# Will this change to a Trainium2 kernel pass its check?

The kernel runs 3 model parts in a row (dcn, ernie, nllbd) on the 8 cores of one Trainium2 chip. It is written with Tile and Bass and kept as a source tree under src/, which a build step joins into one file. The check builds it, runs it in the instruction-level simulator with the race detector on, and compares the outputs with a reference. The source before the change passes.

## The change

~~~diff
--- a/src/dcn/plan.py
+++ b/src/dcn/plan.py
@@ -37,6 +37,6 @@
     *(Buf(f"dcn.x2T{n}", (P, 4, P), "dcn.cross1", "dcn.cross1") for n in range(2)),
     *(Buf(f"dcn.xn{n}", (P, 512), "dcn.out", "dcn.out", F32) for n in range(2)),
     Buf("dcn.junk", (P, 512), "dcn.out", "dcn.out"),
-    Buf("dcn.y", (P, 1024), "dcn.out", "ernie.out0"),
+    Buf("dcn.y", (P, 1024), "dcn.out", "tail3"),
 ]
 
--- a/src/ernie/out.py
+++ b/src/ernie/out.py
@@ -1,4 +1,5 @@
 from src.common.matmul import accumulate
+from src.common.order import mark
 from src.common.shapes import BF16, F32, P
 def block(k, ex, b):
     nc, parts, mid, rows = k.nc, k.arena[f"ernie.d_all{b}"], k.arena[f"ernie.mid{b}"], k.arena[f"ernie.y{b}"]
@@ -7,7 +8,8 @@
     yT = k.tmp([P, 8, 2, 16], BF16, "yT")
     for odd in range(2):
         pick = lambda ap: ap.rearrange("p (c t two) -> p c t two", c=8, two=2)[:, :, :, odd]
-        nc.vector.tensor_add(yT[:, :, odd, :], pick(acc[:]), pick(mid[:]))
+        inst = nc.vector.tensor_add(yT[:, :, odd, :], pick(acc[:]), pick(mid[:]))
+    mark(k, f"out{b}", inst)
     yield
     ps = k.arena.bank("tp", [32, 8, P], BF16)
     for c in range(8):
--- a/src/ernie/plan.py
+++ b/src/ernie/plan.py
@@ -2,44 +2,48 @@
 from src.common.shapes import F32, P
 from src.common.stream import Load
 from src.ernie.config import BLOCKS, TOKENS
+START = ("nllbd.memory", "ernie.attn1", "tail1")
+ATTN = ("ernie.attn0", "ernie.attn1", "tail2")
+MIXED = ("ernie.attn0", "tail1", "tail2")
+MID = ("ernie.attn1", "tail2", "tail2")
+FFN = ("ernie.ffn0", "tail2", "tail3")
+OUT = ("ernie.ffn0", "tail3", "tail3")
 COLUMNS = [("ernie_g_a", 8), ("ernie_g_m", 8)]
 ROWS = []
 LOADS = [
-    Load("ernie.w_q", "ernie_w_q", (P, 8, 256), "dcn.cross1", "ernie.ffn0", after="c1"),
-    Load("ernie.w_k", "ernie_w_k", (P, 8, P), "dcn.cross1", "ernie.ffn0", after="c1"),
-    Load("ernie.w_v", "ernie_w_v", (P, 8, P), "dcn.cross1", "ernie.ffn0", after="c1"),
-    Load("ernie.w_o", "ernie_w_o", (P, 2, 1024), "dcn.cross1", "ernie.attn2", after="c1"),
-    Load("ernie.w_gate", "ernie_w_gate", (P, 8, 384), "ernie.attn0", "ernie.ffn2", after="qkv0"),
-    Load("ernie.w_up", "ernie_w_up", (P, 8, 384), "ernie.attn0", "ernie.ffn2", after="qkv0"),
-    Load("ernie.w_down", "ernie_w_down", (P, 3, 1024), "ernie.attn0", "ernie.ffn2", after="qkv0"),
+    Load("ernie.w_q", "ernie_w_q", (P, 8, 256), "dcn.cross1", "tail1", after="c1"),
+    Load("ernie.w_k", "ernie_w_k", (P, 8, P), "dcn.cross1", "tail1", after="c1"),
+    Load("ernie.w_v", "ernie_w_v", (P, 8, P), "dcn.cross1", "tail1", after="c1"),
+    Load("ernie.w_o", "ernie_w_o", (P, 2, 1024), "dcn.cross1", "tail2", after="c1"),
+    Load("ernie.w_gate", "ernie_w_gate", (P, 8, 384), "ernie.attn0", "tail3", after="qkv0"),
+    Load("ernie.w_up", "ernie_w_up", (P, 8, 384), "ernie.attn0", "tail3", after="qkv0"),
+    Load("ernie.w_down", "ernie_w_down", (P, 3, 1024), "ernie.attn0", "tail3", after="qkv0"),
 ]
-LAST = "ernie.out2"
-WOVEN = ("nllbd.memory", "ernie.attn0", "ernie.ffn0")
 BUFFERS = [b for load in LOADS for b in load.buffers()] + [
     Buf("ernie.angles", (P, 2, 6, 64), "start", "dcn.deep2"),
     *(Buf(f"ernie.angles{i}", (P, 6, 64, 2), "dcn.deep2", "dcn.deep2") for i in range(2)),
-    Buf("ernie.cos", (P, TOKENS), "dcn.deep2", "ernie.ffn0"),
-    Buf("ernie.sin", (P, TOKENS), "dcn.deep2", "ernie.ffn0"),
-    Buf("ernie.x", (P, 8, P), "dcn.hand", "ernie.mid2"),
-    Buf("ernie.kT", (P, TOKENS), "ernie.attn0", "ernie.attn2"),
-    Buf("ernie.v", (P, 6, P), "ernie.attn0", "ernie.attn2"),
+    Buf("ernie.cos", (P, TOKENS), "dcn.deep2", "tail1"),
+    Buf("ernie.sin", (P, TOKENS), "dcn.deep2", "tail1"),
+    Buf("ernie.x", (P, 8, P), "dcn.hand", "tail2"),
+    Buf("ernie.kT", (P, TOKENS), "nllbd.memory", "tail2"),
+    Buf("ernie.v", (P, 6, P), "nllbd.memory", "tail2"),
 ]
 for b in range(BLOCKS):
     BUFFERS += [
-        Buf(f"ernie.raw{b}", (P, 4, 256), WOVEN[b], WOVEN[b] if b == 2 else f"ernie.attn{b}"),
-        Buf(f"ernie.q{b}", (P, 2, 256), WOVEN[b], f"ernie.attn{b}"),
-        Buf(f"ernie.mix{b}", (P, 2, 256), f"ernie.attn{b}", f"ernie.attn{b}"),
-        *(Buf(f"ernie.probs{b}{h}", (P, 256 * b + 256), f"ernie.attn{b}", f"ernie.attn{b}") for h in range(2)),
-        *(Buf(f"ernie.probsT{b}{l}", (P, 2 * b + 2, 2, P), f"ernie.attn{b}", f"ernie.attn{b}") for l in range(2)),
-        Buf(f"ernie.in{b}", (P, 256), "dcn.hand", "ernie.ffn0"),
-        Buf(f"ernie.in_all{b}", (P, 8, 256), "dcn.hand", f"ernie.attn{b}"),
-        Buf(f"ernie.o_send{b}", (P, 8, 256), f"ernie.attn{b}", LAST if b else "ernie.ffn0"),
-        Buf(f"ernie.o_all{b}", (P, 8, 256), "dcn.hand", f"ernie.mid{b}"),
-        Buf(f"ernie.mid{b}", (P, 256), f"ernie.mid{b}", f"ernie.out{b}", F32),
-        Buf(f"ernie.h{b}", (P, 256), f"ernie.mid{b}", LAST),
-        Buf(f"ernie.h_all{b}", (P, 8, 256), "dcn.hand", f"ernie.ffn{b}"),
-        Buf(f"ernie.d_send{b}", (P, 8, 256), f"ernie.ffn{b}", LAST),
-        Buf(f"ernie.d_all{b}", (P, 8, 256), "dcn.hand", f"ernie.out{b}"),
-        Buf(f"ernie.y{b}", (32, 1024), f"ernie.out{b}", LAST),
+        Buf(f"ernie.in{b}", (P, 256), "dcn.hand", "tail1"),
+        Buf(f"ernie.in_all{b}", (P, 8, 256), "dcn.hand", START[b]),
+        Buf(f"ernie.raw{b}", (P, 4, 256), START[b], START[b]),
+        Buf(f"ernie.q{b}", (P, 2, 256), START[b], MIXED[b]),
+        *(Buf(f"ernie.probs{b}{h}", (P, 256 * b + 256), ATTN[b], MIXED[b]) for h in range(2)),
+        *(Buf(f"ernie.probsT{b}{l}", (P, 2 * b + 2, 2, P), ATTN[b], MIXED[b]) for l in range(2)),
+        Buf(f"ernie.mix{b}", (P, 2, 256), ATTN[b], MIXED[b]),
+        Buf(f"ernie.o_send{b}", (P, 8, 256), MIXED[b], FFN[b]),
+        Buf(f"ernie.o_all{b}", (P, 8, 256), "dcn.hand", MID[b]),
+        Buf(f"ernie.mid{b}", (P, 256), MID[b], OUT[b], F32),
+        Buf(f"ernie.h{b}", (P, 256), MID[b], "tail1" if b == 0 else "tail3"),
+        Buf(f"ernie.h_all{b}", (P, 8, 256), "dcn.hand", FFN[b]),
+        Buf(f"ernie.d_send{b}", (P, 8, 256), FFN[b], "tail2" if b == 0 else "tail3"),
+        Buf(f"ernie.d_all{b}", (P, 8, 256), "dcn.hand", OUT[b]),
+        Buf(f"ernie.y{b}", (32, 1024), OUT[b], "tail2" if b == 0 else "tail3"),
     ]
 
--- a/src/main.py
+++ b/src/main.py
@@ -19,7 +19,7 @@
 def tile_stack_dcn_ernie_nllbd_kernel(tc, ins, outs):
     last = ORDER[-1][-1]
     bufs = BUFFERS + consts.buffers(last)
-    bufs += Vectors.buffers("early", "start", "dcn.x", last) + Vectors.buffers("late", "ernie.attn1", "ernie.attn1", last)
+    bufs += Vectors.buffers("early", "start", "dcn.x", last) + Vectors.buffers("late", "ernie.attn1", "ernie.ffn0", last)
     with (
         tc.sbuf_pool(name="arena", bufs=1) as sbuf,
         tc.sbuf_pool(name="work", bufs=2) as work,
--- a/src/nllbd/flow.py
+++ b/src/nllbd/flow.py
@@ -1,18 +1,12 @@
 from src.nllbd import attn_out, cross_attn, ffn, out, self_attn
-def layer(k, ex, at):
-    at("nllbd.self")
+def layer(k, ex):
     yield from self_attn.mix(k, ex)
     yield
-    at("nllbd.self_out")
     yield from attn_out.add(k, ex, "o", "nllbd.mix_all", "nllbd.x", "nllbd.x1")
-    at("nllbd.cross")
     yield from cross_attn.mix(k, ex)
     yield
-    at("nllbd.cross_out")
     yield from attn_out.add(k, ex, "co", "nllbd.cmix_all", "nllbd.x1", "nllbd.x2")
-    at("nllbd.ffn")
     yield from ffn.partial(k, ex)
     yield
-    at("nllbd.out")
     yield from out.output(k, ex)
 
--- a/src/nllbd/plan.py
+++ b/src/nllbd/plan.py
@@ -8,38 +8,38 @@
 EARLY_COLUMNS = [("nllbd_b_ck", 1)]
 EARLY_ROWS = [[("nllbd_b_cv", 0)]]
 LOADS = [
-    Load("nllbd.mem", "nllbd_mem", (P, 3, 1024), "ernie.attn0", "ernie.attn0", after="qkv0"),
-    Load("nllbd.w_ck", "nllbd_w_ck", (P, 8, P), "ernie.attn0", "ernie.attn1", after="qkv0"),
-    Load("nllbd.w_cv", "nllbd_w_cv", (P, 8, P), "ernie.attn0", "ernie.attn1", after="qkv0"),
-    Load("nllbd.w_q", "nllbd_w_q", (P, 8, P), "ernie.attn0", "nllbd.self", after="qkv0"),
-    Load("nllbd.w_k", "nllbd_w_k", (P, 8, P), "ernie.attn0", "nllbd.self", after="qkv0"),
-    Load("nllbd.w_v", "nllbd_w_v", (P, 8, P), "ernie.attn0", "nllbd.self", after="qkv0"),
-    Load("nllbd.w_o", "nllbd_w_o", (P, 8, P), "ernie.attn0", "nllbd.self_out", after="qkv0"),
-    Load("nllbd.w_cq", "nllbd_w_cq", (P, 8, P), "ernie.attn0", "nllbd.cross", after="qkv0"),
-    Load("nllbd.w_co", "nllbd_w_co", (P, 8, P), "ernie.attn0", "nllbd.cross_out", after="qkv0"),
-    Load("nllbd.w_up", "nllbd_w_up", (P, 8, 512), "ernie.ffn0", "nllbd.ffn", after="ffn0"),
-    Load("nllbd.w_down", "nllbd_w_down", (P, 4, 1024), "ernie.ffn0", "nllbd.ffn", after="ffn0"),
+    Load("nllbd.mem", "nllbd_mem", (P, 3, 1024), "ernie.attn0", "ernie.ffn0", after="qkv0"),
+    Load("nllbd.w_ck", "nllbd_w_ck", (P, 8, P), "ernie.attn0", "ernie.ffn0", after="qkv0"),
+    Load("nllbd.w_cv", "nllbd_w_cv", (P, 8, P), "ernie.attn0", "ernie.ffn0", after="qkv0"),
+    Load("nllbd.w_q", "nllbd_w_q", (P, 8, P), "ernie.attn0", "tail2", after="qkv0"),
+    Load("nllbd.w_k", "nllbd_w_k", (P, 8, P), "ernie.attn0", "tail2", after="qkv0"),
+    Load("nllbd.w_v", "nllbd_w_v", (P, 8, P), "ernie.attn0", "tail2", after="qkv0"),
+    Load("nllbd.w_o", "nllbd_w_o", (P, 8, P), "ernie.attn0", "tail2", after="qkv0"),
+    Load("nllbd.w_cq", "nllbd_w_cq", (P, 8, P), "ernie.attn0", "tail3", after="qkv0"),
+    Load("nllbd.w_co", "nllbd_w_co", (P, 8, P), "ernie.attn0", "tail3", after="qkv0"),
+    Load("nllbd.w_up", "nllbd_w_up", (P, 8, 512), "ernie.out0", "tail3", after="out0"),
+    Load("nllbd.w_down", "nllbd_w_down", (P, 4, 1024), "ernie.out0", "tail3", after="out0"),
 ]
 BUFFERS = [b for load in LOADS for b in load.buffers()] + [
-    Buf("nllbd.memT", (P, 8, MEMORY), "nllbd.memory", "ernie.attn1"),
-    Buf("nllbd.kcT", (P, MEMORY), "nllbd.memory", "nllbd.cross"),
-    Buf("nllbd.vc", (P, 3, P), "nllbd.memory", "nllbd.cross"),
-    Buf("nllbd.x", (P, 1024), "dcn.hand", "nllbd.self_out"),
-    Buf("nllbd.q", (P, 2, N), "nllbd.memory", "nllbd.cross"),
-    Buf("nllbd.mix", (P, N), "nllbd.self", "nllbd.self_out"),
-    Buf("nllbd.mix_all", (P, 8, N), "dcn.hand", "nllbd.self_out"),
-    Buf("nllbd.o", (N, P), "nllbd.self_out", "nllbd.self_out"),
-    Buf("nllbd.o_all", (N, 8, P), "dcn.hand", "nllbd.self_out"),
-    Buf("nllbd.x1", (N, 1024), "nllbd.self_out", "nllbd.cross_out", F32),
-    Buf("nllbd.cmix", (P, N), "nllbd.cross", "nllbd.cross_out"),
-    Buf("nllbd.cmix_all", (P, 8, N), "dcn.hand", "nllbd.cross_out"),
-    Buf("nllbd.co", (N, P), "nllbd.cross_out", "nllbd.cross_out"),
-    Buf("nllbd.co_all", (N, 8, P), "dcn.hand", "nllbd.cross_out"),
-    Buf("nllbd.x2", (N, 1024), "nllbd.cross_out", "nllbd.out", F32),
-    Buf("nllbd.part", (N, 8, P), "nllbd.ffn", "nllbd.out"),
-    Buf("nllbd.part_all", (N, 8, P), "dcn.hand", "nllbd.out"),
-    Buf("nllbd.sum", (N, P), "nllbd.out", "nllbd.out", F32),
-    Buf("nllbd.sum_all", (N, 8, P), "dcn.hand", "nllbd.out", F32),
-    Buf("nllbd.y", (N, 1024), "nllbd.out", "nllbd.out"),
+    Buf("nllbd.memT", (P, 8, MEMORY), "ernie.attn1", "ernie.ffn0"),
+    Buf("nllbd.kcT", (P, MEMORY), "ernie.attn1", "tail3"),
+    Buf("nllbd.vc", (P, 3, P), "ernie.attn1", "tail3"),
+    Buf("nllbd.x", (P, 1024), "dcn.hand", "tail2"),
+    Buf("nllbd.q", (P, 2, N), "tail1", "tail3"),
+    Buf("nllbd.mix", (P, N), "tail1", "tail3"),
+    Buf("nllbd.mix_all", (P, 8, N), "dcn.hand", "tail2"),
+    Buf("nllbd.o", (N, P), "tail1", "tail3"),
+    Buf("nllbd.o_all", (N, 8, P), "dcn.hand", "tail2"),
+    Buf("nllbd.x1", (N, 1024), "tail1", "tail3", F32),
+    Buf("nllbd.cmix", (P, N), "tail2", "tail3"),
+    Buf("nllbd.cmix_all", (P, 8, N), "dcn.hand", "tail3"),
+    Buf("nllbd.co", (N, P), "tail2", "tail3"),
+    Buf("nllbd.co_all", (N, 8, P), "dcn.hand", "tail3"),
+    Buf("nllbd.x2", (N, 1024), "tail2", "tail3", F32),
+    Buf("nllbd.part", (N, 8, P), "tail3", "tail3"),
+    Buf("nllbd.part_all", (N, 8, P), "dcn.hand", "tail3"),
+    Buf("nllbd.sum", (N, P), "tail3", "tail3", F32),
+    Buf("nllbd.sum_all", (N, 8, P), "dcn.hand", "tail3", F32),
+    Buf("nllbd.y", (N, 1024), "tail3", "tail3"),
 ]
 
--- a/src/schedule.py
+++ b/src/schedule.py
@@ -11,10 +11,8 @@
 from src.nllbd import flow as nllbd
 from src.nllbd import memory
 ORDER = [
-    ("start", "dcn.x"), ("dcn.deep1",), ("dcn.deep2",), ("dcn.cross1",), ("dcn.out",), ("dcn.hand",), ("nllbd.memory",), ("ernie.attn0",),
-    ("ernie.attn1", "ernie.mid0"), ("ernie.ffn0", "ernie.mid1"),
-    ("ernie.attn2", "ernie.out0", "ernie.ffn1", "ernie.mid2", "ernie.out1", "ernie.ffn2", "ernie.out2", "nllbd.self", "nllbd.self_out",
-     "nllbd.cross", "nllbd.cross_out", "nllbd.ffn", "nllbd.out"),
+    ("start", "dcn.x"), ("dcn.deep1",), ("dcn.deep2",), ("dcn.cross1",), ("dcn.out",), ("dcn.hand",), ("nllbd.memory",),
+    ("ernie.attn0",), ("ernie.attn1",), ("ernie.ffn0", "ernie.out0"), ("tail1",), ("tail2",), ("tail3",),
 ]
 def _start(k):
     k.nc.scalar.preload_act_table_set("natural_log_exp_and_others")
@@ -66,23 +64,23 @@
         )
         _second_block(k, ex, w)
         _third_block(k, ex, w)
-        w.add(n=nllbd.layer(k, ex, at))
-        w.play("am am am aq aq A O")
+        w.add(n=nllbd.layer(k, ex))
+        w.play("A O")
         at("ernie.attn1")
         k.late.load(k.nc.sync)
-        w.play("q Q b m b M x b X b B T")
+        w.play("qq m xX Q mm bb f")
+        at("ernie.ffn0")
+        k.late.turn()
+        w.play("ff F M bbb pP")
+        at("ernie.out0")
         hand.gather(k, ex, 0)
-        k.late.turn()
-        w.play("f")
-        at("ernie.ffn0")
-        w.play("ff r fffF rr R y Y")
+        w.play("B T n rr n rr n R n cc n y n Y c n cc n C gg n")
         hand.gather(k, ex, 1)
-        w.play("pP")
+        w.play("u n u n U n gg n gg n zG n Z")
         hand.gather(k, ex, 2)
-        at("ernie.out0")
-        w.play("cc n g n c n n c n c n gg C n uu U g n g n n g n n G n Z n")
+        w.play("v n vv n v n s vv SV n")
         hand.gather(k, ex, 3)
-        w.play("s S n vv n v n v n vv V n h H N")
+        w.play("hH N")
         w.finish()
 def _second_block(k, ex, w):
     w.add(
~~~

## Review

The diff changes the w.play letters in src/schedule.py, moves hand.gather(k, ex, 0) and retimes many buffers. Which streams do the letters name, where do the phases begin and what does at() do in the old schedule?

~~~text
$ cat -n src/schedule.py | sed -n '1,80p'
1	from src.common import consts
2	from src.common.exchange import opened
3	from src.common.fibers import Weave, run
4	from src.common.shapes import BF16
5	from src.dcn import cross, deep, hand
6	from src.dcn import out as dcn_out
7	from src.dcn import x as dcn_x
8	from src.ernie import attention, attn_out, ffn, mid, qkv, rope
9	from src.ernie import out as ernie_out
10	from src.ernie.config import BLOCKS
11	from src.nllbd import flow as nllbd
12	from src.nllbd import memory
13	ORDER = [
14	    ("start", "dcn.x"), ("dcn.deep1",), ("dcn.deep2",), ("dcn.cross1",), ("dcn.out",), ("dcn.hand",), ("nllbd.memory",), ("ernie.attn0",),
15	    ("ernie.attn1", "ernie.mid0"), ("ernie.ffn0", "ernie.mid1"),
16	    ("ernie.attn2", "ernie.out0", "ernie.ffn1", "ernie.mid2", "ernie.out1", "ernie.ffn2", "ernie.out2", "nllbd.self", "nllbd.self_out",
17	     "nllbd.cross", "nllbd.cross_out", "nllbd.ffn", "nllbd.out"),
18	]
19	def _start(k):
20	    k.nc.scalar.preload_act_table_set("natural_log_exp_and_others")
21	    k.stream.advance("start")
22	    dcn_x.load_die(k)
23	    k.vec.load(k.nc.scalar)
24	    rope.load(k)
25	    k.stream.advance("dcn.x")
26	    consts.build(k)
27	    dcn_x.load_own(k)
28	def _dcn(k, at):
29	    received = [k.arena[f"dcn.{n}"][:] for n in ("z_all", "part_all0", "part_all1")]
30	    with opened(k, len(received), received, dies_only=True) as ex:
31	        dcn_x.turn_die(k)
32	        k.vec.turn()
33	        cross.first(k, ex)
34	        at("dcn.deep1")
35	        deep.first(k)
36	        dcn_x.turn_own(k)
37	        deep.second(k, ex)
38	        rope.tables(k)
39	        cross.begin(k)
40	        dcn_out.gain(k)
41	        run(cross.second(k))
42	        at("dcn.cross1")
43	        for half in range(2):
44	            deep.reduce(k, half)
45	        return dcn_out.output(k, cross.third(k))
46	def _received(k):
47	    names = ["nllbd.x"] + [f"nllbd.{n}_all" for n in ("mix", "o", "cmix", "co", "part", "sum")]
48	    names += [f"ernie.{n}_all{b}" for n in ("in", "o", "h", "d") for b in range(BLOCKS)]
49	    return [k.arena[n][:] for n in names] + [t[:, :] for t in (*k.y0_all, *k.y1_all)]
50	def _layers(k, at, ss):
51	    k.y0_all = [k.nc.dram_tensor(f"y0_all{j}", [256, 1024], BF16) for j in range(hand.PIECES)]
52	    k.y1_all = [k.nc.dram_tensor(f"y1_all{b}", [256, 1024], BF16) for b in range(BLOCKS)]
53	    at("dcn.hand")
54	    with opened(k, len(_received(k)), _received(k)) as ex:
55	        hand.send(k, ex, ss)
56	        at("nllbd.memory")
57	        run(qkv.block(k, 0))
58	        at("ernie.attn0")
59	        w = Weave(
60	            m=memory.keys_values(k),
61	            a=attention.block(k, 0),
62	            o=attn_out.block(k, ex, 0),
63	            x=mid.block(k, ex, 0),
64	            f=ffn.block(k, ex, 0),
65	            p=ernie_out.block(k, ex, 0),
66	        )
67	        _second_block(k, ex, w)
68	        _third_block(k, ex, w)
69	        w.add(n=nllbd.layer(k, ex, at))
70	        w.play("am am am aq aq A O")
71	        at("ernie.attn1")
72	        k.late.load(k.nc.sync)
73	        w.play("q Q b m b M x b X b B T")
74	        hand.gather(k, ex, 0)
75	        k.late.turn()
76	        w.play("f")
77	        at("ernie.ffn0")
78	        w.play("ff r fffF rr R y Y")
79	        hand.gather(k, ex, 1)
80	        w.play("pP")
~~~

The read showed the letters m, a, o, x, f, p, n and at() passed in as an argument; its definition was not in those lines. The diff never calls at() for tail1, tail2 or tail3. What are the remaining letters, and what does at() do?

~~~text
$ cat -n src/schedule.py | sed -n '80,150p'
80	        w.play("pP")
81	        hand.gather(k, ex, 2)
82	        at("ernie.out0")
83	        w.play("cc n g n c n n c n c n gg C n uu U g n g n n g n n G n Z n")
84	        hand.gather(k, ex, 3)
85	        w.play("s S n vv n v n v n vv V n h H N")
86	        w.finish()
87	def _second_block(k, ex, w):
88	    w.add(
89	        q=qkv.block(k, 1),
90	        b=attention.block(k, 1),
91	        t=attn_out.block(k, ex, 1),
92	        y=mid.block(k, ex, 1),
93	        g=ffn.block(k, ex, 1),
94	        s=ernie_out.block(k, ex, 1),
95	    )
96	def _third_block(k, ex, w):
97	    w.add(
98	        r=qkv.block(k, 2),
99	        c=attention.block(k, 2),
100	        u=attn_out.block(k, ex, 2),
101	        z=mid.block(k, ex, 2),
102	        v=ffn.block(k, ex, 2),
103	        h=ernie_out.block(k, ex, 2),
104	    )
105	def run_all(k):
106	    at = lambda stage: k.stream.advance(stage)
107	    with k.tc.manual_schedule():
108	        _start(k)
109	        _layers(k, at, _dcn(k, at))
~~~

The diff moves hand.gather(k, ex, 0), whose call stands at line 74 of src/schedule.py, behind ernie.out0. What does gather read, and from which tiles?

~~~text
$ cat -n src/dcn/hand.py | sed -n '1,60p'
1	from src.common.matmul import turn_chunks
2	from src.common.norms import inverse_root
3	from src.common.shapes import ALU, F32, P
4	from src.common.store import store_rows
5	from src.ernie.config import BLOCKS, EPS
6	PIECES = 4
7	def send(k, ex, ss):
8	    nc, y, scale = k.nc, k.arena["dcn.y"], k.tmp([P, 1], F32, "rstd")
9	    inverse_root(k, scale[:], ss[:, :1], 1.0 / 1024, EPS)
10	    hn = k.arena["dcn.normed"]
11	    nc.vector.tensor_scalar(out=hn[:], in0=y[:], scalar1=scale[:], scalar2=None, op0=ALU.mult)
12	    ps = turn_chunks(k, hn, P, 8)
13	    gain = k.vec.column("ernie_g_a").unsqueeze(2).to_broadcast([P, 8, 32])
14	    for b in range(BLOCKS):
15	        at = slice(32 * (b + 1), 32 * (b + 2))
16	        h = k.arena[f"ernie.in{b}"]
17	        nc.vector.tensor_mul(h[:].rearrange("p (c t) -> p c t", c=8), ps[:, :, at], gain)
18	        ex.gather(k.arena[f"ernie.in_all{b}"][:], h[:])
19	    ps = turn_chunks(k, y, P, 8)
20	    nc.scalar.copy(k.arena["ernie.x"][:], ps[:])
21	def gather(k, ex, j):
22	    ex.gather(k.y0_all[j][:, :], k.arena["dcn.y"][32 * j : 32 * (j + 1), :], "R q f -> S (R q) f")
23	    store_rows(k, k.outs[0], k.y0_all[j], j)
~~~

The letters are now mapped at lines 87-104, at() is k.stream.advance (line 106), and gather (src/dcn/hand.py lines 21-23) sends dcn.y with ex.gather and then stores y0_all. Where do advance, mark, after, the fibers and the arena allocation stand in the tree?

~~~text
$ grep -rnE 'def |^class |mark\(|after=|ORDER' src/common
src/common/fibers.py:1:class Weave:
src/common/fibers.py:2:    def __init__(self, **fibers):
src/common/fibers.py:4:    def add(self, **fibers):
src/common/fibers.py:7:    def play(self, pattern):
src/common/fibers.py:16:    def finish(self):
src/common/fibers.py:19:def run(*fibers):
src/common/arena.py:15:class Buf:
src/common/arena.py:22:    def size(self):
src/common/arena.py:24:def _slack(placed, lo, hi, first, last):
src/common/arena.py:33:def _place(bufs, at, limit, rest):
src/common/arena.py:46:def solve(bufs, order, limit=ARENA_BYTES, rounds=60):
src/common/arena.py:57:class Arena:
src/common/arena.py:58:    def __init__(self, sbuf, psum, bufs, order):
src/common/arena.py:63:    def __getitem__(self, name):
src/common/arena.py:68:    def bank(self, ring, shape, dtype):
src/common/stream.py:6:class Load:
src/common/stream.py:15:    def buffers(self):
src/common/stream.py:18:class Weight:
src/common/stream.py:19:    def __init__(self, k, load):
src/common/stream.py:22:    def __getitem__(self, at):
src/common/stream.py:25:class Stream:
src/common/stream.py:26:    def __init__(self, k, loads):
src/common/stream.py:29:    def weight(self, name):
src/common/stream.py:31:    def advance(self, stage):
src/common/stream.py:35:    def _issue(self, load):
src/common/order.py:3:def mark(k, name, inst):
src/common/order.py:5:def wait_for(k, section, name):
src/common/project.py:3:def opened(k, rows, biases):
src/common/project.py:9:def project(k, xT, w, rows, chunks, biases):
src/common/evac.py:1:def copy(k, dst, src):
src/common/consts.py:6:def buffers(last):
src/common/consts.py:16:def build(k):
src/common/vectors.py:4:class Vectors:
src/common/vectors.py:5:    def __init__(self, k, name, columns, rows):
src/common/vectors.py:16:    def buffers(name, first, turned, last):
src/common/vectors.py:22:    def load(self, queue):
src/common/vectors.py:35:    def turn(self):
src/common/vectors.py:40:    def column(self, name):
src/common/vectors.py:43:    def row_term(self, names, lo, hi):
src/common/matmul.py:2:def accumulate(k, out, pairs):
(63 lines in all)
~~~

The gather at src/dcn/hand.py lines 21-23 goes through ex.gather, and the exchange is opened from src.common.exchange. Which semaphores do the sends and receives count on?

~~~text
$ cat -n src/common/exchange.py | sed -n '1,75p'
1	from contextlib import contextmanager
2	import concourse.bass as bass
3	from concourse import mybir
4	from concourse.replica_groups import get_cc_xor_peer_info
5	from src.common.shapes import GROUP
6	GATHER = "R p f -> S p R f"
7	SCATTER = "R p S f -> S p R f"
8	DIE = 4
9	MASKS = (0x000F, 0x00F0, 0x0F00, 0xF000)
10	ARMS = 256
11	LATEST = 4
12	class Exchange:
13	    def __init__(self, k, cc):
14	        self.k, self.cc, self.free, self.reading = k, cc, list(cc.sems), []
15	    def _semaphores(self):
16	        self.settle(LATEST)
17	        return self.free.pop(0), self.free.pop(0)
18	    def settle(self, keep=0):
19	        while len(self.reading) > keep:
20	            sem, inc, src = self.reading.pop(0)
21	            self.cc.wait_inc(sem, inc, acquire_for_writing=[src], block_collective=True)
22	    def _send(self, dst, src, **how):
23	        sem, read = self._semaphores()
24	        inc = self.cc.remote_dma_broadcast_einops(dst, src, remote_sem=sem, local_sem=read, **how)
25	        self.reading.append((read, self.k.nc.gpsimd.remote_dma_broadcast_local_sem_inc, src))
26	        self.cc.wait_inc(sem, inc, acquire=[dst])
27	    def gather(self, dst, src, pattern=GATHER, **sizes):
28	        self._send(dst, src, repeat=pattern, **({"sizes": sizes} if sizes else {}))
29	    def scatter(self, dst, src, pattern=SCATTER, **sizes):
30	        self._send(dst, src, rearrange=pattern, **({"sizes": sizes} if sizes else {}))
31	    def _to_die(self, dst, part, src):
32	        sem, read = self._semaphores()
33	        for arm in self.k.tc.SwitchCoreId([mybir.EngineType.Pool], n=ARMS):
34	            me, transfers = arm.logical % DIE, []
35	            for mate in range(DIE):
36	                peer = get_cc_xor_peer_info(arm.logical, me ^ mate, node_id_4=arm.node_id_4)
37	                to = bass.Dst(dst[:, me, :], rid=peer.peer_routing_id, pnc=peer.peer_pid, write_sem=sem.sem)
38	                transfers.append(bass.RemoteDMATransfer(dma_engine_mask=MASKS[mate], src=part(mate), dst=to))
39	            self.cc.remote_dma_fused(transfers, local_sem=read)
40	        self.reading.append((read, 16, src[:]))
41	        self.cc.wait_inc(sem, 16, acquire=[dst[:]])
42	    def die_scatter(self, dst, src):
43	        self._to_die(dst, lambda mate: src[:, mate, :], src)
44	    def die_gather(self, dst, src):
45	        self._to_die(dst, lambda mate: src[:], src)
46	@contextmanager
47	def opened(k, transfers, outs, dies_only=False):
48	    with k.tc.collective(replica_groups=GROUP, sems=2 * transfers, shared_outs=outs, alternate_barrier_sems=dies_only) as cc:
49	        ex = Exchange(k, cc)
50	        yield ex
51	        ex.settle()
~~~

Exchange settles down to 4 pending sends before each new one (LATEST = 4, line 11; lines 16 and 18-21), so a source is claimed for writing when a later send pops it, or at the close (line 51). Does the arena, found in src/common/arena.py by the grep, free a source before that, and how does it treat shared bytes and phase groups?

~~~text
$ cat -n src/common/arena.py | sed -n '1,78p'
1	from dataclasses import dataclass
2	from src.common.shapes import BANK, BF16, nbytes
3	ARENA_BYTES = 176 * 1024
4	RESTS = (4, 3, 2, 1, 0)
5	RINGS = {
6	    "acc": (0, 1, 2, 3),
7	    "rows": (4, 5, 0, 1),
8	    "score": (0, 1, 2, 3),
9	    "wide": (0, 2),
10	    "dense": (4, 5),
11	    "tp": (6, 7),
12	    "aux": (6, 7),
13	}
14	@dataclass(frozen=True)
15	class Buf:
16	    name: str
17	    shape: tuple
18	    first: str
19	    last: str
20	    dtype: object = BF16
21	    @property
22	    def size(self):
23	        return -(-nbytes(self.shape, self.dtype) // 32) * 32
24	def _slack(placed, lo, hi, first, last):
25	    slack = 99
26	    for o, size, f, l in placed:
27	        if o < hi and lo < o + size:
28	            gap = max(first - l, f - last)
29	            if gap <= 0:
30	                return None
31	            slack = min(slack, gap)
32	    return slack
33	def _place(bufs, at, limit, rest):
34	    placed, out = [], {}
35	    for b in bufs:
36	        first, last = at[b.first], at[b.last]
37	        assert first <= last, b
38	        spots = []
39	        for o in sorted({0} | {o + size for o, size, _, _ in placed}):
40	            slack = _slack(placed, o, o + b.size, first, last)
41	            if slack is not None:
42	                spots.append((o + b.size > limit, -min(slack, rest), o))
43	        out[b.name] = min(spots)[2]
44	        placed.append((out[b.name], b.size, first, last))
45	    return out, max(bufs, key=lambda b: out[b.name] + b.size)
46	def solve(bufs, order, limit=ARENA_BYTES, rounds=60):
47	    at = {s: i for i, stages in enumerate(order) for s in stages}
48	    for rest in RESTS:
49	        todo = sorted(bufs, key=lambda b: (-b.size, at[b.first], b.name))
50	        for _ in range(rounds):
51	            out, top = _place(todo, at, limit, rest)
52	            if out[top.name] + top.size <= limit:
53	                return out
54	            todo.remove(top)
55	            todo.insert(0, top)
56	    raise AssertionError(f"the arena is too small: {top.name} ends at {out[top.name] + top.size}")
57	class Arena:
58	    def __init__(self, sbuf, psum, bufs, order):
59	        self.sbuf, self.psum = sbuf, psum
60	        self.bufs = {b.name: b for b in bufs}
61	        self.offsets = solve(bufs, order)
62	        self.tiles, self.turn = {}, {}
63	    def __getitem__(self, name):
64	        if name not in self.tiles:
65	            b = self.bufs[name]
66	            self.tiles[name] = self.sbuf.tile(list(b.shape), b.dtype, offset=self.offsets[name], name=name.replace(".", "_"))
67	        return self.tiles[name]
68	    def bank(self, ring, shape, dtype):
69	        i = self.turn[ring] = self.turn.get(ring, -1) + 1
70	        starts = RINGS[ring]
71	        return self.psum.tile(list(shape), dtype, offset=starts[i % len(starts)] * BANK, name=f"{ring}{i}")
~~~

Sources are settled late and the schedule plays letters one by one, so the position of each send among the yields decides. In which file and between which yields does each fiber send, mark or wait?

~~~text
$ grep -rnE 'yield|ex\.(gather|scatter)|mark\(|wait_for\(|^def |islower|isupper|lower\(|next\(|self\.fibers' src/ernie
src/ernie/rope.py:3:def load(k):
src/ernie/rope.py:6:def tables(k):
src/ernie/rope.py:12:def turn(k, out, raw, ps, b):
src/ernie/mid.py:5:def block(k, ex, b):
src/ernie/mid.py:18:    yield
src/ernie/mid.py:24:    ex.gather(k.arena[f"ernie.h_all{b}"][:], hT[:])
src/ernie/attention.py:6:def _scores(k, q, l, tile):
src/ernie/attention.py:15:def _turned(k, out, probs, total, tile, head):
src/ernie/attention.py:23:def block(k, b):
src/ernie/attention.py:41:    yield
src/ernie/attention.py:43:    yield
src/ernie/attention.py:45:    yield
src/ernie/attention.py:47:    yield
src/ernie/attention.py:49:    yield
src/ernie/ffn.py:6:def _silu(k, gate):
src/ernie/ffn.py:15:def block(k, ex, b):
src/ernie/ffn.py:25:    mark(k, f"ffn{b}", k.last)
src/ernie/ffn.py:26:    yield
src/ernie/ffn.py:30:    yield
src/ernie/ffn.py:34:    yield
src/ernie/ffn.py:43:            yield
src/ernie/ffn.py:44:    ex.scatter(k.arena[f"ernie.d_all{b}"][:], send[:])
src/ernie/attn_out.py:4:def block(k, ex, b):
src/ernie/attn_out.py:15:            yield
src/ernie/attn_out.py:16:    ex.scatter(k.arena[f"ernie.o_all{b}"][:], send[:])
src/ernie/qkv.py:6:def block(k, b):
src/ernie/qkv.py:17:        mark(k, f"qkv{b}", inst)
src/ernie/qkv.py:18:        yield
src/ernie/qkv.py:23:        yield
src/ernie/out.py:3:def block(k, ex, b):
src/ernie/out.py:11:    yield
src/ernie/out.py:17:        ex.gather(k.arena["nllbd.x"][:], rows[16:32, :], "R (l i) f -> S (l R i) f", l=2, i=8)
src/ernie/out.py:18:    ex.gather(k.y1_all[b][:, :], rows[:], "R q f -> S (R q) f")
src/ernie/out.py:20:def _store(k, b):
~~~

Arena (lines 24-32) lets tiles share bytes only when their ORDER intervals do not overlap, so tail1, tail2 and tail3 hold only if the played letters respect them; RINGS (lines 5-13) share banks. Where does the n fiber of src/nllbd, together with m, yield, send, take banks and open arena tiles?

~~~text
$ grep -rnE 'yield|bank\(|tmp\(|ex\.(gather|scatter)|^def |^    nc.*arena|= .*arena\[|opened\(|project\(|turn_chunks' src/nllbd
src/nllbd/cross_attn.py:5:def mix(k, ex):
src/nllbd/cross_attn.py:6:    hT = k.tmp([P, 8, ROWS], BF16, "turned")
src/nllbd/cross_attn.py:7:    yield from norm.turned(k, hT, k.arena["nllbd.x1"], "c")
src/nllbd/cross_attn.py:8:    yield
src/nllbd/cross_attn.py:10:    yield
src/nllbd/cross_attn.py:11:    vc = k.arena["nllbd.vc"]
src/nllbd/cross_attn.py:12:    yield from attend(k, k.arena["nllbd.cmix"], k.arena["nllbd.kcT"][:], [vc[:, r, :] for r in range(3)], P, causal=False)
src/nllbd/cross_attn.py:13:    ex.gather(k.arena["nllbd.cmix_all"][:], k.arena["nllbd.cmix"][:])
src/nllbd/norm.py:1:from src.common.matmul import accumulate, turn_chunks
src/nllbd/norm.py:5:def turned(k, hT, x, which):
src/nllbd/norm.py:7:    xn = k.tmp([ROWS, 1024], BF16, "row16")
src/nllbd/norm.py:9:    yield
src/nllbd/norm.py:12:        ps = turn_chunks(k, xn[:, 512 * half : 512 * (half + 1)], ROWS, 4)
src/nllbd/norm.py:20:def queries(k, hT, weight, bias):
src/nllbd/norm.py:22:    acc = k.arena.bank("aux", [P, ROWS], F32)
src/nllbd/norm.py:25:    heads = k.arena["heads"][:].unsqueeze(2).to_broadcast([P, 2, ROWS])
src/nllbd/flow.py:2:def layer(k, ex, at):
src/nllbd/flow.py:4:    yield from self_attn.mix(k, ex)
src/nllbd/flow.py:5:    yield
src/nllbd/flow.py:7:    yield from attn_out.add(k, ex, "o", "nllbd.mix_all", "nllbd.x", "nllbd.x1")
src/nllbd/flow.py:9:    yield from cross_attn.mix(k, ex)
src/nllbd/flow.py:10:    yield
src/nllbd/flow.py:12:    yield from attn_out.add(k, ex, "co", "nllbd.cmix_all", "nllbd.x1", "nllbd.x2")
src/nllbd/flow.py:14:    yield from ffn.partial(k, ex)
src/nllbd/flow.py:15:    yield
src/nllbd/flow.py:17:    yield from out.output(k, ex)
src/nllbd/memory.py:2:from src.common.matmul import accumulate, turn_chunks
src/nllbd/memory.py:5:def keys_values(k):
src/nllbd/memory.py:6:    mem, memT, wk, wv = k.weight("nllbd.mem"), k.arena["nllbd.memT"], k.weight("nllbd.w_ck"), k.weight("nllbd.w_cv")
src/nllbd/memory.py:8:        ps = turn_chunks(k, mem[:, b, :], P, 8)
src/nllbd/memory.py:10:        yield
src/nllbd/memory.py:11:    acc = k.arena.bank("dense", [P, MEMORY], F32)
src/nllbd/memory.py:14:    yield
src/nllbd/memory.py:15:    acc = k.arena.bank("dense", [P, 3, P], F32)
src/nllbd/self_attn.py:7:def mix(k, ex):
src/nllbd/self_attn.py:9:    hT = k.tmp([P, 8, ROWS], BF16, "turned")
src/nllbd/self_attn.py:10:    yield from norm.turned(k, hT, k.arena["nllbd.x"][:ROWS, :], "a")
src/nllbd/self_attn.py:11:    yield
src/nllbd/self_attn.py:13:    acc = k.arena.bank("aux", [P, ROWS], F32)
src/nllbd/self_attn.py:15:    kT = k.tmp([P, ROWS], BF16, "keys")
(77 lines in all)
~~~

The f, g and v fibers come from src/ernie/ffn.py, which by the grep yields at lines 26, 30, 34 and 43, and the diff lets g and v interleave with others. Which PSUM banks and tmp tiles stay live across these yields, and when is d_send opened?

~~~text
$ cat -n src/ernie/ffn.py | sed -n '1,45p'
1	from src.common.evac import copy
2	from src.common.matmul import accumulate
3	from src.common.order import mark
4	from src.common.shapes import ACT, ALU, BF16, F32, P
5	LOWEST = -44.0
6	def _silu(k, gate):
7	    nc, n = k.nc, gate.shape[1]
8	    g, e, out = (k.tmp([P, n], t, name) for t, name in ((F32, f"gate{n}"), (F32, f"exp{n}"), (BF16, f"silu{n}")))
9	    k.last = nc.vector.tensor_scalar(out=g[:], in0=gate, scalar1=LOWEST, scalar2=None, op0=ALU.max)
10	    nc.scalar.activation(e[:], g[:], ACT.Exp, scale=-1.0)
11	    nc.scalar.activation(e[:], e[:], ACT.Ln, bias=1.0)
12	    nc.scalar.activation(e[:], e[:], ACT.Exp, scale=-1.0)
13	    nc.vector.tensor_mul(out[:], g[:], e[:])
14	    return out
15	def block(k, ex, b):
16	    h, send = k.arena[f"ernie.h_all{b}"], k.arena[f"ernie.d_send{b}"]
17	    wg, wu, wd = (k.weight(f"ernie.w_{n}") for n in ("gate", "up", "down"))
18	    hid = [k.tmp([P, 256], BF16, f"hidden{j}") for j in range(3)]
19	    def products(*parts):
20	        acc = k.arena.bank("dense", [P, 2, 8, 32], F32)
21	        for i, (w, j) in enumerate(parts):
22	            accumulate(k, acc[:, i], [(w[:, c, P * j : P * (j + 1)], h[:, :, 32 * c : 32 * (c + 1)]) for c in range(8)])
23	        return acc[:].rearrange("p i s t -> p (i s t)")
24	    s01 = _silu(k, products((wg, 0), (wg, 1)))
25	    mark(k, f"ffn{b}", k.last)
26	    yield
27	    acc = products((wg, 2), (wu, 0))
28	    s2 = _silu(k, acc[:, :256])
29	    k.nc.vector.tensor_mul(hid[0][:], acc[:, 256:], s01[:, :256])
30	    yield
31	    acc = products((wu, 1), (wu, 2))
32	    k.nc.vector.tensor_mul(hid[1][:], acc[:, :256], s01[:, 256:])
33	    k.nc.vector.tensor_mul(hid[2][:], acc[:, 256:], s2[:])
34	    yield
35	    out = send[:].rearrange("p s (m t) -> p m s t", m=8)
36	    for m in range(0, 8, 2):
37	        acc = k.arena.bank("dense", [P, 2, 8, 32], F32)
38	        for j in range(2):
39	            flat = acc[:, j].rearrange("p s t -> p (s t)")
40	            accumulate(k, flat, [(wd[:, i, P * (m + j) : P * (m + j + 1)], hid[i][:]) for i in range(3)])
41	        copy(k, out[:, m : m + 2], acc[:])
42	        if m < 6:
43	            yield
44	    ex.scatter(k.arena[f"ernie.d_all{b}"][:], send[:])
~~~

ffn keeps hid, s01 and s2 over yields but no bank, and opens d_send in its first step, so d_send2 (tail3) opens at the first v. Is the n fiber past the reads of its tail2 tiles by then, and is nllbd.part (tail3) opened only after Z? The loops and yields of src/nllbd should give the step count.

~~~text
$ grep -rnE '^ +yield|^ +for |"nllbd\.part"|^def (add|partial|output|attend)' src/nllbd
src/nllbd/cross_attn.py:7:    yield from norm.turned(k, hT, k.arena["nllbd.x1"], "c")
src/nllbd/cross_attn.py:8:    yield
src/nllbd/cross_attn.py:10:    yield
src/nllbd/cross_attn.py:12:    yield from attend(k, k.arena["nllbd.cmix"], k.arena["nllbd.kcT"][:], [vc[:, r, :] for r in range(3)], P, causal=False)
src/nllbd/norm.py:9:    yield
src/nllbd/norm.py:11:    for half in range(2):
src/nllbd/norm.py:13:        for i in range(4):
src/nllbd/flow.py:4:    yield from self_attn.mix(k, ex)
src/nllbd/flow.py:5:    yield
src/nllbd/flow.py:7:    yield from attn_out.add(k, ex, "o", "nllbd.mix_all", "nllbd.x", "nllbd.x1")
src/nllbd/flow.py:9:    yield from cross_attn.mix(k, ex)
src/nllbd/flow.py:10:    yield
src/nllbd/flow.py:12:    yield from attn_out.add(k, ex, "co", "nllbd.cmix_all", "nllbd.x1", "nllbd.x2")
src/nllbd/flow.py:14:    yield from ffn.partial(k, ex)
src/nllbd/flow.py:15:    yield
src/nllbd/flow.py:17:    yield from out.output(k, ex)
src/nllbd/plan.py:39:    Buf("nllbd.part", (N, 8, P), "nllbd.ffn", "nllbd.out"),
src/nllbd/memory.py:7:    for b in range(3):
src/nllbd/memory.py:10:        yield
src/nllbd/memory.py:14:    yield
src/nllbd/memory.py:16:    for b in range(3):
src/nllbd/self_attn.py:10:    yield from norm.turned(k, hT, k.arena["nllbd.x"][:ROWS, :], "a")
src/nllbd/self_attn.py:11:    yield
src/nllbd/self_attn.py:22:    yield
src/nllbd/self_attn.py:23:    yield from attend(k, k.arena["nllbd.mix"], kT[:], [v[:]], ROWS, causal=True)
src/nllbd/ffn.py:7:def partial(k, ex):
src/nllbd/ffn.py:10:    yield from norm.turned(k, hT, k.arena["nllbd.x2"], "m")
src/nllbd/ffn.py:11:    yield
src/nllbd/ffn.py:13:    for pair in (0, 2):
src/nllbd/ffn.py:15:        for j in range(2):
src/nllbd/ffn.py:17:        for j in range(2):
src/nllbd/ffn.py:19:    yield
src/nllbd/ffn.py:20:    out = k.arena["nllbd.part"]
src/nllbd/ffn.py:21:    for n, at in enumerate(HALVES):
src/nllbd/attn_out.py:4:def add(k, ex, name, mixed, x, out):
src/nllbd/attn_out.py:11:    yield
src/nllbd/attend.py:6:def attend(k, out, kT, values, tile, causal):
src/nllbd/attend.py:11:    for h in range(HEADS):
src/nllbd/attend.py:19:    yield
src/nllbd/attend.py:20:    for h, (probs, total) in enumerate(heads):
(45 lines in all)
~~~

Banks rotate by ring and share numbers (RINGS, src/common/arena.py lines 5-13), while the grep of src/ernie gave yields, sends, marks and function definitions. Which banks and tmp tiles are taken before a yield in attention, qkv, mid and attn_out?

~~~text
$ grep -rnE '^ +(yield|for )|bank\(|tmp\(|opened\(|project\(|turn_chunks\(' src/ernie
src/ernie/rope.py:4:    for i, name in enumerate(("ernie_cos", "ernie_sin")):
src/ernie/rope.py:7:    for i, name in enumerate(("ernie.cos", "ernie.sin")):
src/ernie/rope.py:10:        ps = turn_chunks(k, both[:].rearrange("p b i two -> p (b i two)"), P, 6)
src/ernie/rope.py:17:    from_raw, from_ps = k.tmp([P, n, 256], BF16, "rope_a"), k.tmp([P, n, 256], BF16, "rope_b")
src/ernie/mid.py:9:    acc = k.arena.bank("aux", [P, 8, 32], F32)
src/ernie/mid.py:12:    sq = k.tmp([P, 256], BF16, "square")
src/ernie/mid.py:15:    gained = k.tmp([P, 8, 32], F32, "normed")
src/ernie/mid.py:18:    yield
src/ernie/mid.py:19:    ss = k.arena.bank("aux", [P, 32], F32)
src/ernie/mid.py:21:    scale = k.tmp([P, 32], F32, "scale32")
src/ernie/attention.py:8:    s = k.arena.bank("wide", [P, 1024], F32) if n > 512 else k.arena.bank("score", [P, 512], F32)
src/ernie/attention.py:9:    for lo in range(0, n, 512):
src/ernie/attention.py:17:    for r0 in range(0, tile + 1, 4):
src/ernie/attention.py:19:        ps = k.arena.bank("tp", [P, n, P], F32)
src/ernie/attention.py:20:        for r in range(n):
src/ernie/attention.py:28:        for head in range(HEADS):
src/ernie/attention.py:34:        for head, (probs, total) in enumerate(heads):
src/ernie/attention.py:37:        acc = k.arena.bank("aux", [P, HEADS, P], F32)
src/ernie/attention.py:41:    yield
src/ernie/attention.py:43:    yield
src/ernie/attention.py:45:    yield
src/ernie/attention.py:47:    yield
src/ernie/attention.py:49:    yield
src/ernie/ffn.py:8:    g, e, out = (k.tmp([P, n], t, name) for t, name in ((F32, f"gate{n}"), (F32, f"exp{n}"), (BF16, f"silu{n}")))
src/ernie/ffn.py:18:    hid = [k.tmp([P, 256], BF16, f"hidden{j}") for j in range(3)]
src/ernie/ffn.py:20:        acc = k.arena.bank("dense", [P, 2, 8, 32], F32)
src/ernie/ffn.py:21:        for i, (w, j) in enumerate(parts):
src/ernie/ffn.py:26:    yield
src/ernie/ffn.py:30:    yield
src/ernie/ffn.py:34:    yield
src/ernie/ffn.py:36:    for m in range(0, 8, 2):
src/ernie/ffn.py:37:        acc = k.arena.bank("dense", [P, 2, 8, 32], F32)
src/ernie/ffn.py:38:        for j in range(2):
src/ernie/ffn.py:43:            yield
src/ernie/attn_out.py:7:    for m in range(0, 8, 2):
src/ernie/attn_out.py:8:        acc = k.arena.bank("dense", [P, 2, 256], F32)
src/ernie/attn_out.py:9:        for j in range(2):
src/ernie/attn_out.py:12:        for j in range(2):
src/ernie/attn_out.py:15:            yield
src/ernie/qkv.py:12:    for lo in (0, 2):
(56 lines in all)
~~~

How do marks and waits (out0) work, and which banks does qkv take across its yields?

~~~text
$ grep -rnE 'inst\b|wait_for|marks|critical|section|bank\("(acc|rows)"|rope\.turn|ps = |ps\[|load\.after|raw\[|islower|isupper|add_dep|after=' src
src/ernie/rope.py:10:        ps = turn_chunks(k, both[:].rearrange("p b i two -> p (b i two)"), P, 6)
src/ernie/rope.py:11:        k.nc.vector.tensor_copy(k.arena[name][:].rearrange("p (b t) -> p b t", b=6), ps[:])
src/ernie/rope.py:17:    from_raw, from_ps = k.tmp([P, n, 256], BF16, "rope_a"), k.tmp([P, n, 256], BF16, "rope_b")
src/ernie/rope.py:18:    k.nc.vector.tensor_mul(from_raw[:], raw, cos)
src/ernie/rope.py:19:    k.nc.vector.tensor_mul(from_ps[:], ps, sin)
src/ernie/rope.py:20:    k.nc.vector.tensor_add(out, from_raw[:], from_ps[:])
src/ernie/plan.py:8:    Load("ernie.w_q", "ernie_w_q", (P, 8, 256), "dcn.cross1", "ernie.ffn0", after="c1"),
src/ernie/plan.py:9:    Load("ernie.w_k", "ernie_w_k", (P, 8, P), "dcn.cross1", "ernie.ffn0", after="c1"),
src/ernie/plan.py:10:    Load("ernie.w_v", "ernie_w_v", (P, 8, P), "dcn.cross1", "ernie.ffn0", after="c1"),
src/ernie/plan.py:11:    Load("ernie.w_o", "ernie_w_o", (P, 2, 1024), "dcn.cross1", "ernie.attn2", after="c1"),
src/ernie/plan.py:12:    Load("ernie.w_gate", "ernie_w_gate", (P, 8, 384), "ernie.attn0", "ernie.ffn2", after="qkv0"),
src/ernie/plan.py:13:    Load("ernie.w_up", "ernie_w_up", (P, 8, 384), "ernie.attn0", "ernie.ffn2", after="qkv0"),
src/ernie/plan.py:14:    Load("ernie.w_down", "ernie_w_down", (P, 3, 1024), "ernie.attn0", "ernie.ffn2", after="qkv0"),
src/ernie/attention.py:19:        ps = k.arena.bank("tp", [P, n, P], F32)
src/ernie/attention.py:21:            accumulate(k, ps[:, r, :], [(probs[:, P * (r0 + r) : P * (r0 + r + 1)], diag[:])])
src/ernie/attention.py:22:        copy(k, out[:, r0 : r0 + n, head, :], ps[:])
src/ernie/qkv.py:16:        inst = k.nc.scalar.copy(raw[:, lo : lo + 2, :], acc[:].rearrange("p g l r i -> p g (l r i)"))
src/ernie/qkv.py:17:        mark(k, f"qkv{b}", inst)
src/ernie/qkv.py:20:        ps = k.arena.bank("dense", [P, n, 256], F32)
src/ernie/qkv.py:21:        accumulate(k, ps[:], [(k.arena["rot"][:], raw[:, lo : lo + n, :])])
src/ernie/qkv.py:22:        rope.turn(k, out, raw[:, lo : lo + n, :], ps[:], b)
src/ernie/qkv.py:24:    ps = k.arena.bank("tp", [P, 2, P], BF16)
src/ernie/qkv.py:26:        k.nc.tensor.transpose(ps[:, l, :], raw[:, 3, P * l : P * (l + 1)], k.arena["ident"][:])
src/ernie/qkv.py:27:    copy(k, k.arena["ernie.v"][:, 2 * b : 2 * b + 2, :], ps[:])
src/ernie/out.py:12:    ps = k.arena.bank("tp", [32, 8, P], BF16)
src/ernie/out.py:14:        nc.tensor.transpose(ps[:, c, :], yT[:, c].rearrange("p o t -> p (o t)"), k.arena["ident"][:])
src/ernie/out.py:15:    nc.scalar.copy(rows[:], ps[:].rearrange("q c f -> q (c f)"))
src/nllbd/norm.py:12:        ps = turn_chunks(k, xn[:, 512 * half : 512 * (half + 1)], ROWS, 4)
src/nllbd/norm.py:17:                nc.scalar.activation(hT[:, c, :], ps[:, i, :], ACT.Identity, bias=b, scale=g)
src/nllbd/norm.py:19:                nc.vector.tensor_scalar(out=hT[:, c, :], in0=ps[:, i, :], scalar1=g, scalar2=b, op0=ALU.mult, op1=ALU.add)
src/nllbd/plan.py:11:    Load("nllbd.mem", "nllbd_mem", (P, 3, 1024), "ernie.attn0", "ernie.attn0", after="qkv0"),
src/nllbd/plan.py:12:    Load("nllbd.w_ck", "nllbd_w_ck", (P, 8, P), "ernie.attn0", "ernie.attn1", after="qkv0"),
src/nllbd/plan.py:13:    Load("nllbd.w_cv", "nllbd_w_cv", (P, 8, P), "ernie.attn0", "ernie.attn1", after="qkv0"),
src/nllbd/plan.py:14:    Load("nllbd.w_q", "nllbd_w_q", (P, 8, P), "ernie.attn0", "nllbd.self", after="qkv0"),
src/nllbd/plan.py:15:    Load("nllbd.w_k", "nllbd_w_k", (P, 8, P), "ernie.attn0", "nllbd.self", after="qkv0"),
src/nllbd/plan.py:16:    Load("nllbd.w_v", "nllbd_w_v", (P, 8, P), "ernie.attn0", "nllbd.self", after="qkv0"),
src/nllbd/plan.py:17:    Load("nllbd.w_o", "nllbd_w_o", (P, 8, P), "ernie.attn0", "nllbd.self_out", after="qkv0"),
src/nllbd/plan.py:18:    Load("nllbd.w_cq", "nllbd_w_cq", (P, 8, P), "ernie.attn0", "nllbd.cross", after="qkv0"),
src/nllbd/plan.py:19:    Load("nllbd.w_co", "nllbd_w_co", (P, 8, P), "ernie.attn0", "nllbd.cross_out", after="qkv0"),
src/nllbd/plan.py:20:    Load("nllbd.w_up", "nllbd_w_up", (P, 8, 512), "ernie.ffn0", "nllbd.ffn", after="ffn0"),
(81 lines in all)
~~~

Of the banks seen in qkv, ring dense at line 20 is read at line 22, before the yield at line 23, and tp at line 24 is read at line 27, with no yield after it; the printed lines do not show how marks and waits work. Open points include the arena fit, order.py, the loader, some tmp rotations and how Weave plays upper and lower case. Does the changed kernel pass the check?

## Verdict

1. The diff redates arena tiles to tail1, tail2 and tail3, replays the fibers, moves gather 0 behind ernie.out0 and loads nllbd.w_up and w_down after mark out0. 2. Before, the late work shared one ORDER group, so its tiles could not share bytes. Now arena.py lines 24-32 allow sharing between tails, and the play order has to fit them. 3. n: nllbd.part (tail3) opens after the yield at nllbd/ffn.py:19. The fifteenth n stands before Z and the sixteenth after the first v. 4. ernie/ffn.py:16 opens d_send2 at the first v, after C, U, G and Z. 5. Exchange settles a source five sends later (exchange.py:18-21). o_send0 is send 4 and gather 0 likely send 9, since the sends of three inputs, o, h, d, nllbd.x and y1_all[0] come before it; it is settled before T opens o_send1. dcn.y lasts to tail3, the last index, so its four gathers (hand.py:21-23) find it intact. 6. Step p sets out0 before the ernie.out0 loads, so the wait has its producer ahead. 7. The ffn, mid and qkv banks seen are used up before a yield. 8. Open: the solver's fit in 176 KiB, order.py, stream.py and the tmp tiles of attend. The fit weighs most, but the tails shorten many lifetimes, so it likely holds. The kernel likely passes.

Forecast: passes.

## The check

~~~text
tile_stack_dcn_ernie_nllbd.py: 45 modules, 1248 lines
Relative error of output 0 in the simulator: 3.261e-03
Relative error of output 1 in the simulator: 4.745e-03
Relative error of output 2 in the simulator: 5.923e-03
1 passed
~~~

## What the pass rests on

The check passed with three outputs compared. The reviewed lifetime of dcn.y to tail3 guards the four gathers at src/dcn/hand.py line 22. What does the library do when a tile is placed at an offset over an older tile that still has later accesses: does it release the older one, wait, or refuse?

~~~text
$ grep -rnE 'overlap|release|waiting for tile slot|offset: int|potentially conflicting' lib/concourse/tile.py
(library or docs, not printed)
~~~

Which lines of src/ name dcn.y?

~~~text
$ grep -rnE '"dcn\.y"|tail3"\) for|\("tail|ernie\.h\{b\}"' src
src/ernie/plan.py:43:        Buf(f"ernie.h{b}", (P, 256), MID[b], "tail1" if b == 0 else "tail3"),
src/ernie/mid.py:7:    mid, hT = k.arena[f"ernie.mid{b}"], k.arena[f"ernie.h{b}"]
src/schedule.py:15:    ("ernie.attn0",), ("ernie.attn1",), ("ernie.ffn0", "ernie.out0"), ("tail1",), ("tail2",), ("tail3",),
src/dcn/hand.py:8:    nc, y, scale = k.nc, k.arena["dcn.y"], k.tmp([P, 1], F32, "rstd")
src/dcn/hand.py:22:    ex.gather(k.y0_all[j][:, :], k.arena["dcn.y"][32 * j : 32 * (j + 1), :], "R q f -> S (R q) f")
src/dcn/plan.py:40:    Buf("dcn.y", (P, 1024), "dcn.out", "tail3"),
src/dcn/out.py:12:    nc, y, x3, gain = k.nc, k.arena["dcn.y"], k.arena["dcn.x3"], k.arena["dcn.gain"]
~~~

The src grep lists dcn.y in dcn/out.py line 12 and hand.py lines 8 and 22. Do the docs say what happens to an older tile read after a newer one takes its bytes?

~~~text
$ grep -rnE 'tile slot|same offset|offset=|last use|overlapping tile|released? (when|after|at)|conflicting with' docs
(library or docs, not printed)
~~~

What do the Rust stubs and libraries of the tree say about explicit offsets and slots for pool tiles?

~~~text
$ grep -rnE 'waiting for tile slot|tile slot|explicit offset|offset.*(overlap|alias)|potentially conflicting' lib/concourse
(library or docs, not printed)
~~~

The docs grep pointed to docs/trainium-docs/programming-models/02-tile.md lines 48-65, where a first write waits for earlier users; the grep of lib/concourse gave nothing on the slots of pool tiles. What follows for reads of the older tile after the newer one's write: a refusal, a wait, or foreign bytes?

~~~text
$ cat -n docs/trainium-docs/programming-models/02-tile.md | sed -n '46,68p'
(library or docs, not printed)
~~~

Line 48 of 02-tile.md answers a part: for tiles placed with offset=, the first write to a tile is held back until every older tile already written on those bytes has been used for the last time. If dcn.y ends at dcn.hand in the plan although line 22 of src/dcn/hand.py still reads it, does the build stop?

The last stage of dcn.y in src/dcn/plan.py line 40 keeps other arena tiles off the bytes that the four gathers of src/dcn/hand.py line 22 read. Ended at dcn.hand, the interval lets the solver place later tiles there. The first write of such a tile must wait for the last gather of dcn.y, while that gather stands behind sends which need the blocked results. Tile's scheduler should find this cycle at the build.

~~~diff
--- a/src/dcn/plan.py
+++ b/src/dcn/plan.py
@@ -37,6 +37,6 @@
     *(Buf(f"dcn.x2T{n}", (P, 4, P), "dcn.cross1", "dcn.cross1") for n in range(2)),
     *(Buf(f"dcn.xn{n}", (P, 512), "dcn.out", "dcn.out", F32) for n in range(2)),
     Buf("dcn.junk", (P, 512), "dcn.out", "dcn.out"),
-    Buf("dcn.y", (P, 1024), "dcn.out", "tail3"),
+    Buf("dcn.y", (P, 1024), "dcn.out", "dcn.hand"),
 ]
 
~~~

The build should stop with a deadlock from Tile's scheduler about a tile slot or release: a later tile on the bytes of dcn.y likely waits for a gather that is queued behind that tile's own users.

~~~text
tile_stack_dcn_ernie_nllbd.py: 45 modules, 1248 lines
E   concourse.bass_interp.DeadlockException: Deadlock detected!
E   Tile nllbd_w_up_0_2068 (needed by I-3167, InstRemoteWaitInc from src/common/stream.py:42) is waiting for a slot of tag 'offset=50272 bytes=8192 bufs=1 align_bytes=32' of pool 'arena' (bufs=1); live tiles on the bytes of that tag's free slots: dcn_y_1335.
E   If tiles on the same bytes must be live at the same time, give one of them other bytes, for example with offset= or a larger ring window.
Core 0 deadlocked waiting for tile slot nllbd_w_up_0_2068 (space=SB, bytes=1048576, tag=Some("offset=50272 bytes=8192 bufs=1 align_bytes=32_arena_95")) in I-3167
(cores stuck: [0]; every core's waits and its program are in check.log)
1 failed
~~~

## Why

With dcn.y planned to tail3, the last ORDER group, src/common/arena.py lines 24-32 give its bytes to no later tile, and the four gathers at src/dcn/hand.py line 22 still read them. The broken run bears this out: with the interval ended at dcn.hand, Tile's scheduler stopped the build, because nllbd_w_up_0_2068, needed by I-3167 from src/common/stream.py line 42, waited for bytes on which dcn_y_1335 was live. In the changed schedule that load is issued at ernie.out0, before all four gathers. No run isolates the other redated tiles, the new letter order, the out0 mark or the settling of sources. To carry away: the kernel held with dcn.y planned to the last ORDER group, and failed when its planned interval ended before its gathers and nllbd.w_up was placed on its bytes.

Read before the verdict: src/schedule.py:1-80, src/schedule.py:80-150, src/dcn/hand.py:1-60, src/common/exchange.py:1-75, src/common/arena.py:1-78, src/ernie/ffn.py:1-45.
